# Will this change to a Trainium2 kernel pass its check?

The kernel runs 3 model parts in a row (beit, dsv2, gptneo) on the 8 cores of one Trainium2 chip. It is written with Tile and Bass and kept as a source tree under src/, which a build step joins into one file. The check builds it, runs it in the instruction-level simulator with the race detector on, and compares the outputs with a reference. The source before the change passes.

## The change

~~~diff
--- a/src/beit/weights.py
+++ b/src/beit/weights.py
@@ -3,6 +3,7 @@
 from src.common.norms import fold_gain
 from src.common.types import ALU
 from src.common.vectors import load
+EARLY = 5
 INTO = ("g_a", "b_a")
 VECS = ("b_o", "ls_a", "g_m", "b_m", "b_down", "ls_m")
 def vec(b, name):
@@ -23,13 +24,13 @@
     for n, name in enumerate(("w_q", "w_k", "w_v")):
         k.nc.sync.dma_start(b.wqkv[:, n], k.ins["beit_" + name][:, :].rearrange("(p j) n -> p j n", j=J))
 def out(k, b):
-    k.stream.load([(b.wo, [(b.wo[:], k.ins["beit_w_o"][:, :].rearrange("(r p) n -> p r n", p=128))])])
+    k.stream.load([(b.wo, [(b.wo[:], k.ins["beit_w_o"][:, :].rearrange("(r p) n -> p r n", p=128))])], depth=EARLY)
 def second(k, b):
     i = k.ins
     k.stream.load([
         (b.wup, [(b.wup[:], i["beit_w_up"][:, :].rearrange("(j p) n -> p j n", p=128))]),
         (b.wdown, [(b.wdown[:], i["beit_w_down"][:, :].rearrange("(m p) n -> p m n", p=128))]),
-    ])
+    ], depth=EARLY)
 def bias(k, b):
     bias = vec(b, "b_a")
     b.bias_ps, b.row_ps = k.arena.ps("mix", [128, 2]), k.arena.ps("gemm", [1, 128])
--- a/src/common/stream.py
+++ b/src/common/stream.py
@@ -1,17 +1,19 @@
-RING = 4
+RING = 2
 LIMIT = 2048
 class Stream:
     def __init__(self, k):
         self.k, self.turn = k, 0
         self.ring = [k.tc.alloc_semaphore(f"stream{i}") for i in range(RING)]
-    def load(self, loads, after=None):
+    def load(self, loads, after=None, depth=2):
         tc = self.k.tc
         for tile, pieces in loads:
             sem = self.ring[self.turn % RING]
             self.turn += 1
             pieces = [part for dst, src in pieces for part in split(dst, src)]
             with tc.tile_critical(name=f"load{self.turn}", done={(sem, 16 * len(pieces)): [tile]}) as section:
-                for dst, src in pieces:
+                for i, (dst, src) in enumerate(pieces):
+                    if i >= depth:
+                        self.k.nc.sync.wait_ge(sem, 16 * (i - depth + 1))
                     self.k.nc.sync.dma_start(dst, src).then_inc(sem, 16)
             if after:
                 self.k.order.wait(section, after)
~~~

## Review

The diff rewrites Stream.load in src/common/stream.py: ring 4 becomes 2, and a wait_ge with a running count enters the section. This read is to show the whole file: how does split cut pieces, and does anything reset the semaphores of the ring between turns?

~~~text
$ cat -n src/common/stream.py | sed -n '1,60p'
1	RING = 4
2	LIMIT = 2048
3	class Stream:
4	    def __init__(self, k):
5	        self.k, self.turn = k, 0
6	        self.ring = [k.tc.alloc_semaphore(f"stream{i}") for i in range(RING)]
7	    def load(self, loads, after=None):
8	        tc = self.k.tc
9	        for tile, pieces in loads:
10	            sem = self.ring[self.turn % RING]
11	            self.turn += 1
12	            pieces = [part for dst, src in pieces for part in split(dst, src)]
13	            with tc.tile_critical(name=f"load{self.turn}", done={(sem, 16 * len(pieces)): [tile]}) as section:
14	                for dst, src in pieces:
15	                    self.k.nc.sync.dma_start(dst, src).then_inc(sem, 16)
16	            if after:
17	                self.k.order.wait(section, after)
18	def split(dst, src):
19	    width = 2 * dst.shape[-1]
20	    if len(dst.shape) == 2 or width > LIMIT:
21	        if width <= LIMIT:
22	            return [(dst, src)]
23	        step = LIMIT // 2
24	        cols = [slice(a, min(a + step, dst.shape[-1])) for a in range(0, dst.shape[-1], step)]
25	        if len(dst.shape) == 2:
26	            return [(dst[:, c], src[:, c]) for c in cols]
27	        return [(dst[:, i, c], src[:, i, c]) for i in range(dst.shape[1]) for c in cols]
28	    step, n = max(1, LIMIT // width), dst.shape[1]
29	    return [(dst[:, a:min(a + step, n)], src[:, a:min(a + step, n)]) for a in range(0, n, step)]
~~~

The file shows no clear of the ring's semaphores; split cuts at 2048 bytes along the last axis or groups rows. Risks so far: a running wait met by other transfers' increments, a semaphore reused after two sections, a blocked sync engine. This grep asks: which calls pass through stream.load, and who else touches the ring?

~~~text
$ grep -rnE 'stream\b|Stream\(|\.ring\b|tile_critical\(' src
src/gptneo/weights.py:11:    k.stream.load([(g.k_past, [(g.k_past[:], rows("k_past"))]), (g.v_past, [(g.v_past[:], rows("v_past"))])], after)
src/gptneo/weights.py:14:    k.stream.load([
src/schedule.py:72:    k.stream.load(d.loads[:count], after)
src/common/section.py:31:        with self.k.tc.tile_critical(name=self.name, done=done) as section:
src/common/stream.py:6:        self.ring = [k.tc.alloc_semaphore(f"stream{i}") for i in range(RING)]
src/common/stream.py:10:            sem = self.ring[self.turn % RING]
src/common/stream.py:13:            with tc.tile_critical(name=f"load{self.turn}", done={(sem, 16 * len(pieces)): [tile]}) as section:
src/common/machine.py:6:from src.common.stream import Stream
src/common/machine.py:14:        self.stream = Stream(self)
src/common/exchange.py:19:        with self.k.tc.collective(replica_groups=GROUPS, shared_outs=list(dsts), sems=len(dsts), stream=f"lane{self.turn}") as cc:
src/beit/weights.py:26:    k.stream.load([(b.wo, [(b.wo[:], k.ins["beit_w_o"][:, :].rearrange("(r p) n -> p r n", p=128))])])
src/beit/weights.py:29:    k.stream.load([
src/dsv2/weights.py:18:    k.stream.load([(d.wkv_raw, [(d.wkv_raw[:], by_group(k.ins["dsv2_w_kv"][:, :]))])])
src/dsv2/weights.py:20:    k.stream.load([(d.wq_raw, [(d.wq_raw[:], by_group(k.ins["dsv2_w_q"][:, :]))])])
src/dsv2/weights.py:22:    k.stream.load([(d.wlift, [(d.wlift[:], by_group(k.ins["dsv2_w_lift"][:, :]))])], after)
src/dsv2/weights.py:24:    k.stream.load([(d.wo2, [(d.wo2[:], k.ins["dsv2_w_o"][:, :].rearrange("(e p) n -> p e n", p=128))])], after)
src/dsv2/weights.py:36:    k.stream.load([(d.wd, [
~~~

Each load stays wrapped in tile_critical with a done mapping of semaphore and count, as at line 13 before the change. This grep asks where lib/concourse defines tile_critical.

~~~text
$ grep -rnE 'tile_critical|sem_clear|semaphore race|SemaphoreRace' lib/concourse
(library or docs, not printed)
~~~

The src grep listed every stream.load caller (src/gptneo/weights.py, src/schedule.py, src/beit/weights.py, src/dsv2/weights.py) and no further user of the ring. The lib grep placed tile_critical at lib/concourse/tile_rust.pyi line 849. This read asks: is the done semaphore cleared at entry or is its count carried over?

~~~text
$ cat -n lib/concourse/tile_rust.pyi | sed -n '845,924p'
(library or docs, not printed)
~~~

Those lines gave the signature of tile_critical with its done mapping and nothing on clearing, so the question stays open. From the same name done=, this grep in docs asks: what do the pages say of the semaphore's reset, of reuse by a later section, and of waits inside the section?

~~~text
$ grep -rnE 'done=|`done`|tile_critical.*(semaphore|clear|zero)|by 1 (from|for) each|sixteen|16 (increments|queues|engines|rings)|out of order|SemaphoreRace|semaphore race' docs
(library or docs, not printed)
~~~

The docs grep pointed to docs/trainium-docs/programming-models/02-tile.md lines 118-160: a done= value is relative to the semaphore's count at the start of its section, and one semaphore may serve several sections. This read of those lines asks: does a wait_ge inside the body also count from entry, and what is said of earlier increments that are still under way?

~~~text
$ cat -n docs/trainium-docs/programming-models/02-tile.md | sed -n '116,165p'
(library or docs, not printed)
~~~

By line 157, for a semaphore listed in done=, Tile raises the body's own wait_ge by the count reached at entry, and holds an increment back until the section before has its full count; ring reuse is thereby ordered but serialised. The race inside one section stays open. The src grep showed a loader at src/schedule.py line 72: what do after and order place around those sections?

~~~text
$ cat -n src/schedule.py | sed -n '1,80p'
1	from concourse import mybir
2	from src.beit import attention as beit_attention
3	from src.beit import close as beit_close
4	from src.beit import ffn as beit_ffn
5	from src.beit import merge as beit_merge
6	from src.beit import prologue as beit_prologue
7	from src.beit import qkv as beit_qkv
8	from src.beit import weights as beit_weights
9	from src.beit.plan import Plan as BeitPlan
10	from src.common import vectors
11	from src.common.consts import EXP_LN
12	from src.common.machine import Machine
13	from src.common.order import finish
14	from src.common.types import ACT
15	from src.dsv2 import attention as dsv2_attention
16	from src.dsv2 import close as dsv2_close
17	from src.dsv2 import enter as dsv2_enter
18	from src.dsv2 import fold as dsv2_fold
19	from src.dsv2 import latent as dsv2_latent
20	from src.dsv2 import lift as dsv2_lift
21	from src.dsv2 import merge as dsv2_merge
22	from src.dsv2 import moe_down as dsv2_moe_down
23	from src.dsv2 import moe_norm as dsv2_moe_norm
24	from src.dsv2 import moe_up as dsv2_moe_up
25	from src.dsv2 import query as dsv2_query
26	from src.dsv2 import weights as dsv2_weights
27	from src.dsv2.plan import Plan as Dsv2Plan
28	from src.gptneo import attention as gptneo_attention
29	from src.gptneo import close as gptneo_close
30	from src.gptneo import enter as gptneo_enter
31	from src.gptneo import keys as gptneo_keys
32	from src.gptneo import qkv as gptneo_qkv
33	from src.gptneo import weights as gptneo_weights
34	from src.gptneo.plan import Plan as GptneoPlan
35	ORDERED = {mybir.EngineType.PE, mybir.EngineType.Activation, mybir.EngineType.DVE, mybir.EngineType.Pool}
36	def run(tc, ins, outs):
37	    with Machine(tc, ins, outs) as k, tc.manual_schedule(engines=ORDERED):
38	        b, d, g = BeitPlan(k), Dsv2Plan(k), GptneoPlan(k)
39	        begin(k, b, d, g)
40	        beit_heads(k, b, d)
41	        beit_merged(k, b, d, g)
42	        later = entry(k, b, d)
43	        rows = middle(k, b, d, *later)
44	        experts(k, b, d, g)
45	        tail(k, d, g, rows)
46	def begin(k, b, d, g):
47	    b.weights()
48	    b.entry()
49	    beit_prologue.load(k, b)
50	    beit_weights.vectors(k, b)
51	    beit_weights.first(k, b)
52	    b.heads()
53	    beit_attention.load_bias(k, b)
54	    k.consts.build()
55	    me = k.nc.gpsimd.partition_id()
56	    beit_qkv.ones(k, b)
57	    beit_weights.out(k, b)
58	    d.tables()
59	    d.raw()
60	    d.attention_weights()
61	    d.moe_weights()
62	    g.vectors()
63	    beit_prologue.load_own(k, b, me)
64	    beit_weights.late_vectors(k, b)
65	    dsv2_weights.vectors(k, d, me)
66	    gptneo_weights.vectors(k, g)
67	    beit_weights.second(k, b)
68	    dsv2_weights.latents(k, d)
69	    dsv2_weights.queries(k, d)
70	    d.loads = dsv2_weights.experts(k, d)
71	def stream_experts(k, d, count, after):
72	    k.stream.load(d.loads[:count], after)
73	    d.loads = d.loads[count:]
74	def beit_heads(k, b, d):
75	    with k.exchange.open(b.mixR[:]) as (mix,):
76	        beit_prologue.run(k, b)
77	        beit_qkv.run(k, b)
78	        dsv2_fold.natural(k, d)
79	        beit_attention.run(k, b)
80	        beit_merge.send(b, mix)
~~~

Named in the diff is a wait of 16 times (i - depth + 1) with up to depth transfers in flight on one semaphore. Bass docs or stubs may state the rule for such waits. This grep in lib/concourse/race_detector.pyi asks: what condition raises SemaphoreRace?

~~~text
$ grep -rnE '[Ss]emaphore|wait|inc' lib/concourse/race_detector.pyi
(library or docs, not printed)
~~~

src/schedule.py line 37 opens a manual schedule over PE, Activation, DVE and Pool (line 35), while stream_experts (lines 71-73) loads the experts in portions and hands after on. The stub grep placed SemaphoreRace at race_detector.pyi line 42. This read asks: which pairs of wait and increment does the detector refuse?

~~~text
$ cat -n lib/concourse/race_detector.pyi | sed -n '1,80p'
(library or docs, not printed)
~~~

Lines 1-80 declare SemaphoreRace without its rule, so which waits are refused is still open. From the diff's wait_ge below the count of transfers under way, this grep in docs asks: do the pages state how a partial wait over several DMAs on one semaphore is treated in hardware and in the race detector?

~~~text
$ grep -rnE '(several|multiple|two|both|more) DMAs.*semaphore|semaphore.*(several|multiple|two|both) DMAs|share.? (a|one|the) semaphore|(partial|intermediate).*(wait|semaphore)|race detector.*(semaphore|wait)|(semaphore|wait_ge).*race detector|in flight.*semaphore|semaphore.*in flight|same semaphore' docs
(library or docs, not printed)
~~~

The grep pointed to docs/trainium-docs/engines/05-dma-engines.md line 152, on two DMAs in flight with one semaphore: a wait for fewer than all can pass before the earlier one has landed. This read of lines 146-170 asks: does the detector refuse such a wait by itself, or only an access that relies on it?

~~~text
$ cat -n docs/trainium-docs/engines/05-dma-engines.md | sed -n '146,170p'
(library or docs, not printed)
~~~

Line 152 says that with two DMAs in flight on one semaphore, a wait that counts up to the earlier one can pass before that one has fully landed, because early engine completions of the later one fill the count; whether the detector raises on the wait itself was not shown. The wait exists only where a load has more pieces than depth. From the tile names in the callers, this grep asks: what shapes have these tiles, and who passes after?

~~~text
$ grep -rnE '(wo|wup|wdown|wo2|wd|wkv_raw|wq_raw|wlift|k_past|v_past)\b.*(= |\[128|tile\()|stream_experts\(|^(J|D|H|F|HID|DIM|WIDTH|FF) = ' src
src/gptneo/plan.py:12:        self.wo = sb("w_a", 24 * KB, [P, HEADS, N * P], BF, "wo3")
src/gptneo/plan.py:13:        self.k_past = sb("w_eff", 0, [P, PAIRS, HEAD], BF, "k_past")
src/gptneo/plan.py:15:        self.v_past = sb("w_att", 0, [P, PAIRS, HEAD], BF, "v_past")
src/schedule.py:71:def stream_experts(k, d, count, after):
src/schedule.py:106:        stream_experts(k, d, 2, after="h2")
src/schedule.py:149:        stream_experts(k, d, 3, after="kv")
src/schedule.py:167:        stream_experts(k, d, 1, after="part5")
src/schedule.py:175:        stream_experts(k, d, len(d.loads), after="h3")
src/beit/config.py:4:J = D // 128
src/beit/config.py:6:HID = 512
src/beit/plan.py:9:        self.wo = sb("w_a", 6 * KB, [P, CORES, J * P], BF, "wo")
src/beit/plan.py:10:        self.wup = sb("w_a", 22 * KB, [P, J, HID], BF, "wup")
src/beit/plan.py:11:        self.wdown = sb("w_a", 30 * KB, [P, M, J * P], BF, "wdown")
src/dsv2/config.py:8:J = 8
src/dsv2/plan.py:19:        self.wq_raw = sb("w_raw", 0, [P, N, HEADS * QDIM], BF, "wq_raw")
src/dsv2/plan.py:20:        self.wkv_raw = sb("w_raw", 12 * KB, [P, N, L * P + 64], BF, "wkv_raw")
src/dsv2/plan.py:25:        self.wlift = sb("w_att", 0, [P, L, HEADS * (NOPE + VDIM)], BF, "wlift")
src/dsv2/plan.py:26:        self.wo2 = sb("w_att", 4 * KB, [P, HEADS, N * P], BF, "wo2")
src/dsv2/plan.py:35:        self.wd = self.sb("w_raw", 0, [P, HTILES, N * P], BF, "wd")
src/dsv2/weights.py:40:        (d.wd[a:a + s, whole + 1, :], shared[128:SHARED, :]),
~~~

The grep gave wo as [P, CORES, J * P] at 6 KB and wup at 22 KB, and the experts' after names at src/schedule.py lines 106, 149, 167 and 175. The 16 KB between those offsets fits eight rows of 2048 bytes, likely eight pieces. The order of after stays open. Does the run refuse the partial wait?

## Verdict

1. The change halves the ring to two semaphores and makes sync wait inside a section for 16 * (i - depth + 1) while up to depth transfers add to that same semaphore. 2. Before, stream.py lines 13-15 had no inner wait; the done value, 16 * len(pieces), was reached only when every piece had landed. That full wait still guards the tile's readers, so a data race is unlikely. 3. Ring reuse: 02-tile.md lines 147 and 157 say done values count from entry, Tile adds a listed semaphore's entry count to the waits of the body on it, and an increment waits for the previous section's full count. Sharing two semaphores is therefore ordered. 4. Blocking: each inner wait needs increments of DMAs already issued in its own section, so it should progress. What the after names at schedule.py lines 106, 149, 167 and 175 stand for was not read; a cycle through them stays open, weighed as unlikely. 5. Heaviest risk: wo in beit/plan.py line 9 has 16 KB before wup, likely eight 2048-byte rows, and split gives one piece per row. With depth 5, the sixth piece waits for 16 while five pieces, 5 * 16 = 80 increments, are outstanding. 05-dma-engines.md line 152 says another DMA's engine completions can fill such a count. Nothing orders those increments with the wait. The detector's own rule was not seen; it likely raises SemaphoreRace.

Forecast: semaphore race.

## The check

~~~text
tile_stack_beit_dsv2_gptneo.py: 47 modules, 1688 lines
E   concourse.bass_interp.WorkerRaceCondition: Worker process crashed during simulation: 1 (exit code 1), 2 (exit code 1), 3 (exit code 1), 4 (exit code 1), 5 (exit code 1), 6 (exit code 1), 7 (exit code 1), 8 (exit code 1)
E   Worker 1 raised bass_rust.SemaphoreRace: SP (I-206) waits for semaphore $101 stream0 >= 16, which can be met by SP (I-200) (incremented it to 16) and also by SP (I-204) (incremented it to 80): on hardware the wait may pass after either.
E   (The other workers' errors are in this exception's `raised`, and on stderr.)
1 failed
~~~

## Finding the cause

The run did refuse the partial wait: stream0 >= 16 on SP can be met by I-200 (to 16) or by I-204 (to 80), five transfers on one semaphore. A cure with several semaphores per load would list several done keys per section. From order.wait in stream.py, this grep asks: does Order use the section's semaphores or its last instruction?

~~~text
$ grep -rnE 'def wait|section|add_manual_dep|alloc_semaphore' src/common
src/common/section.py:25:        nc, sems = self.k.nc, self.k.section_sems
src/common/section.py:31:        with self.k.tc.tile_critical(name=self.name, done=done) as section:
src/common/section.py:41:        return section
src/common/section.py:43:    return {e: k.tc.alloc_semaphore(f"section_{e}") for e in ENGINES}
src/common/gemm.py:6:def warm(k, section, bank, rhs, tile, count):
src/common/gemm.py:8:        section.pe([bank, tile, k.consts.ident], lambda: idle(k, bank, rhs, count))
src/common/stream.py:6:        self.ring = [k.tc.alloc_semaphore(f"stream{i}") for i in range(RING)]
src/common/stream.py:13:            with tc.tile_critical(name=f"load{self.turn}", done={(sem, 16 * len(pieces)): [tile]}) as section:
src/common/stream.py:19:                self.k.order.wait(section, after)
src/common/order.py:13:    def wait(self, inst, name):
src/common/order.py:15:        self.tc.add_manual_dep(inst.ins if isinstance(inst, bass.BassInstruction) else inst, self.marks[name].ins.name, info, reason=f"behind {name}")
src/common/machine.py:5:from src.common.section import open_semaphores
src/common/machine.py:17:        self.section_sems = open_semaphores(self)
src/common/softmax.py:13:def invert(k, section, out, out_tile, sums, sums_tile, after):
src/common/softmax.py:14:    a = section.act([sums_tile, out_tile], lambda: k.nc.scalar.activation(out, sums, ACT.Ln), after)
src/common/softmax.py:15:    return section.act([out_tile], lambda: k.nc.scalar.activation(out, out, ACT.Exp, scale=-1.0), [a])
~~~

Order.wait at order.py lines 13-15 adds a manual dependency from the section object to a mark, and names no semaphore. Another user of done, src/common/section.py line 31, was listed. This read asks: does that section put several semaphores into one done mapping with one tile under more than one key?

~~~text
$ cat -n src/common/section.py | sed -n '1,44p'
1	ENGINES = ("tensor", "scalar", "vector")
2	class Section:
3	    def __init__(self, k, name):
4	        self.k, self.name = k, name
5	        self.ops, self.count = [], dict.fromkeys(ENGINES, 0)
6	        self.last = {}
7	    def pe(self, tiles, fn, after=()):
8	        return self._add("tensor", tiles, fn, after)
9	    def act(self, tiles, fn, after=()):
10	        return self._add("scalar", tiles, fn, after)
11	    def dve(self, tiles, fn, after=()):
12	        return self._add("vector", tiles, fn, after)
13	    def on(self, engine, tiles, fn, after=()):
14	        return self._add(engine, tiles, fn, after)
15	    def uncounted(self, engine, fn):
16	        self.ops.append((engine, fn, None))
17	    def _add(self, engine, tiles, fn, after):
18	        self.count[engine] += 1
19	        ticket = (engine, self.count[engine])
20	        for t in tiles:
21	            self.last.setdefault(id(t), (t, {}))[1][engine] = ticket[1]
22	        self.ops.append((engine, fn, tuple(after)))
23	        return ticket
24	    def run(self):
25	        nc, sems = self.k.nc, self.k.section_sems
26	        done = {(sems[e], n): [] for e, n in self.count.items() if n}
27	        for tile, counts in self.last.values():
28	            for engine, n in counts.items():
29	                done.setdefault((sems[engine], n), []).append(tile)
30	        seen = {e: dict.fromkeys(ENGINES, 0) for e in ENGINES}
31	        with self.k.tc.tile_critical(name=self.name, done=done) as section:
32	            for engine, fn, after in self.ops:
33	                if after is None:
34	                    fn()
35	                    continue
36	                for other, n in after:
37	                    if seen[engine][other] < n:
38	                        getattr(nc, engine).wait_ge(sems[other], n)
39	                        seen[engine][other] = n
40	                fn().then_inc(sems[engine], 1)
41	        return section
42	def open_semaphores(k):
43	    return {e: k.tc.alloc_semaphore(f"section_{e}") for e in ENGINES}
44	def pipeline(k, name, steps, banks):
~~~

The cure adds semaphores to the ring, so their supply matters. From alloc_semaphore in stream.py line 6, this grep in check.log asks: does the last check's output name warnings on semaphores, or further races besides stream0?

~~~text
$ grep -rnE '[Ss]emaphore.*(stream|free|exhaust|left)|[Ww]arning|SemaphoreRace:|RaceCondition:' check.log
42:bass_rust.SemaphoreRace: SP (I-206) waits for semaphore $101 stream0 >= 16, which can be met by SP (I-200) (incremented it to 16) and also by SP (I-204) (incremented it to 80): on hardware the wait may pass after either.
56:bass_rust.SemaphoreRace: SP (I-206) waits for semaphore $101 stream0 >= 16, which can be met by SP (I-200) (incremented it to 16) and also by SP (I-204) (incremented it to 80): on hardware the wait may pass after either.
70:bass_rust.SemaphoreRace: SP (I-206) waits for semaphore $101 stream0 >= 16, which can be met by SP (I-200) (incremented it to 16) and also by SP (I-204) (incremented it to 80): on hardware the wait may pass after either.
84:bass_rust.SemaphoreRace: SP (I-206) waits for semaphore $101 stream0 >= 16, which can be met by SP (I-200) (incremented it to 16) and also by SP (I-204) (incremented it to 80): on hardware the wait may pass after either.
98:bass_rust.SemaphoreRace: SP (I-206) waits for semaphore $101 stream0 >= 16, which can be met by SP (I-200) (incremented it to 16) and also by SP (I-204) (incremented it to 80): on hardware the wait may pass after either.
112:bass_rust.SemaphoreRace: SP (I-206) waits for semaphore $101 stream0 >= 16, which can be met by SP (I-200) (incremented it to 16) and also by SP (I-204) (incremented it to 80): on hardware the wait may pass after either.
126:bass_rust.SemaphoreRace: SP (I-206) waits for semaphore $101 stream0 >= 16, which can be met by SP (I-200) (incremented it to 16) and also by SP (I-204) (incremented it to 80): on hardware the wait may pass after either.
140:bass_rust.SemaphoreRace: SP (I-206) waits for semaphore $101 stream0 >= 16, which can be met by SP (I-200) (incremented it to 16) and also by SP (I-204) (incremented it to 80): on hardware the wait may pass after either.
154:E   concourse.bass_interp.WorkerRaceCondition: Worker process crashed during simulation: 1 (exit code 1), 2 (exit code 1), 3 (exit code 1), 4 (exit code 1), 5 (exit code 1), 6 (exit code 1), 7 (exit code 1), 8 (exit code 1)
155:E   Worker 1 raised bass_rust.SemaphoreRace: SP (I-206) waits for semaphore $101 stream0 >= 16, which can be met by SP (I-200) (incremented it to 16) and also by SP (I-204) (incremented it to 80): on hardware the wait may pass after either.
~~~

Section.run puts several semaphores into done and one tile under several keys, lines 26-31, so that form is in use. The check.log lines that matched show the same stream0 race repeatedly and no second kind. Does one semaphore per slot in flight, within each of the two ring places, pass the check?

The detector names SP I-206, a wait for stream0 >= 16 that I-200 (to 16) and I-204 (to 80) can both meet. The count 80 is 5 * 16: with EARLY = 5 in src/beit/weights.py, a load has five transfers in flight on one semaphore when its sixth piece waits for 16 * (5 - 5 + 1) = 16. Each transfer's engines finish independently, so a mixture of increments from the five can make up 16, and the wait does not prove that the first transfer landed. The line of the change that set it off is the new wait_ge in Stream.load, on a semaphore shared by all pieces of the section. Giving each slot in flight its own semaphore leaves one outstanding transfer behind each wait.

~~~diff
--- a/src/common/stream.py
+++ b/src/common/stream.py
@@ -1,19 +1,22 @@
 RING = 2
+SLOTS = 5
 LIMIT = 2048
 class Stream:
     def __init__(self, k):
         self.k, self.turn = k, 0
-        self.ring = [k.tc.alloc_semaphore(f"stream{i}") for i in range(RING)]
+        self.ring = [[k.tc.alloc_semaphore(f"stream{i}_{s}") for s in range(SLOTS)] for i in range(RING)]
     def load(self, loads, after=None, depth=2):
         tc = self.k.tc
         for tile, pieces in loads:
-            sem = self.ring[self.turn % RING]
+            sems = self.ring[self.turn % RING][:depth]
             self.turn += 1
             pieces = [part for dst, src in pieces for part in split(dst, src)]
-            with tc.tile_critical(name=f"load{self.turn}", done={(sem, 16 * len(pieces)): [tile]}) as section:
+            done = {(sem, 16 * len(pieces[s::depth])): [tile] for s, sem in enumerate(sems) if pieces[s::depth]}
+            with tc.tile_critical(name=f"load{self.turn}", done=done) as section:
                 for i, (dst, src) in enumerate(pieces):
+                    sem = sems[i % depth]
                     if i >= depth:
-                        self.k.nc.sync.wait_ge(sem, 16 * (i - depth + 1))
+                        self.k.nc.sync.wait_ge(sem, 16 * (i // depth))
                     self.k.nc.sync.dma_start(dst, src).then_inc(sem, 16)
             if after:
                 self.k.order.wait(section, after)
~~~

The semaphore race on stream0 should be gone, because each wait then has one outstanding transfer on its semaphore, and the full counts under done still cover all pieces of a tile. The kernel likely passes; the order through after, whose marks were not read, is the remaining doubt.

~~~text
tile_stack_beit_dsv2_gptneo.py: 47 modules, 1691 lines
Relative error of output 0 in the simulator: 3.499e-03
Relative error of output 1 in the simulator: 6.287e-03
Relative error of output 2 in the simulator: 6.807e-03
1 passed
~~~

The fix was run again with one part left out at a time (lines of the changed kernel):
- src/common/stream.py:2: needed; without it: E   NameError: name 'SLOTS' is not defined
- src/common/stream.py:6: needed; without it: E   TypeError: 'bass_rust.SemaphoreHandle' object is not subscriptable
- src/common/stream.py:10: needed; without it: E   NameError: name 'sems' is not defined
- src/common/stream.py:13: needed; without it: E   UnboundLocalError: cannot access local variable 'sem' where it is not associated with a value
- src/common/stream.py:15: needed; without it: E   NameError: name 'sem' is not defined
- src/common/stream.py:16: needed; without it: E   concourse.bass_interp.DeadlockException: Deadlock detected!

## Why

In src/common/stream.py the changed Stream.load issues up to depth transfers on one semaphore, then makes sync wait for 16 * (i - depth + 1) before each further one. With EARLY = 5, five transfers can bring stream0 to 80 while the first wait asks for 16; the run raised SemaphoreRace because I-200 (to 16) and I-204 (to 80) could both meet it. The message names no tile; wo is likely. The run with one semaphore per slot passed, RING = 2 and both depths kept. That patch changed semaphores, done counts and inner wait together, so the runs do not isolate the separate semaphores. In these runs an inner wait for part of the increments its section had issued on a stream semaphore failed, while inner waits for all of them, and done values covering every piece, held.

Read before the verdict: src/common/stream.py:1-60, lib/concourse/tile_rust.pyi:845-924, docs/trainium-docs/programming-models/02-tile.md:116-165, src/schedule.py:1-80, lib/concourse/race_detector.pyi:1-80, docs/trainium-docs/engines/05-dma-engines.md:146-170.
